# Will this change to a Trainium2 kernel pass its check?

The kernel runs 3 model parts in a row (bertb, ebf, cerebras) on the 8 cores of one Trainium2 chip. It is written with Tile and Bass and kept as a source tree under src/, which a build step joins into one file. The check builds it, runs it in the instruction-level simulator with the race detector on, and compares the outputs with a reference. The source before the change passes.

## The change

~~~diff
--- a/src/common/exchange.py
+++ b/src/common/exchange.py
@@ -41,4 +41,18 @@
     k.nc.gpsimd.wait_ge(k.s.granted, ARRIVED * 3)
 def engines(rank):
     return 16 if rank < 4 else 8
+def probe(k, i):
+    for arm in k.nc.gpsimd.switch_core_id(n=128):
+        rank = arm.logical % N_CORE
+        phys = groups.logical_to_physical_core_id(arm.logical - rank)
+        to = type(arm.pa).from_phys(phys)
+        mask = groups.get_dma_mask_from_physical(arm.pa.phys, phys)
+        k.nc.gpsimd.remote_dma(
+            out_ap=k.t["par"][rank : rank + 1, 5 + i : 6 + i], in_ap=k.t["par"][0:1, 4:5], remote_sem=k.s.rx[f"probe{i}{rank}"], local_sem=k.s.first["probe_sent"], pid=to.pnc, routing_id=to.rid, dma_engine_mask=mask
+        )
+    for arm in k.nc.gpsimd.switch_core_id(n=128):
+        if arm.logical % N_CORE == 0:
+            for r in range(N_CORE):
+                k.nc.gpsimd.wait_ge(k.s.rx[f"probe{i}{r}"], engines(r))
+                k.nc.gpsimd.nop()
 
--- a/src/common/sems.py
+++ b/src/common/sems.py
@@ -14,8 +14,8 @@
     granted: object
     done: tuple
 ATT = ("sc", "mx", "nm", "rw", "rc", "st", "ex", "av", "mv")
-RX = ("mix0a", "mix0b", "mix0c", "key0", "key1", "val0", "val1", "hand", "seg2", "mix2a", "mix2b", "row2a", "row2b", "sum2a", "sum2b", "out0", "out1", "out2a", "out2b", "kv_free", "hand_free", "cer_free")
-FIRST = ("pid", "wk", "wq", "wv", "x0", "x1", "x2", "x3", "x4", "vec", "row", "rows0", "xpad", "own", "bcast", "bcast0", "pbpad", "row1", "row2", "vec2", "xs2", "ebf_bias0", "ebf_bias1")
+RX = ("mix0a", "mix0b", "mix0c", "key0", "key1", "val0", "val1", "hand", "seg2", "mix2a", "mix2b", "row2a", "row2b", "sum2a", "sum2b", "out0", "out1", "out2a", "out2b", "kv_free", "hand_free", "cer_free") + tuple(f"probe{i}{r}" for i in range(3) for r in range(8))
+FIRST = ("pid", "wk", "wq", "wv", "x0", "x1", "x2", "x3", "x4", "vec", "row", "rows0", "xpad", "own", "bcast", "bcast0", "pbpad", "row1", "row2", "vec2", "xs2", "ebf_bias0", "ebf_bias1", "probe_sent")
 def alloc(tc):
     new = tc.alloc_semaphore
     return Sems(
--- a/src/schedule.py
+++ b/src/schedule.py
@@ -68,6 +68,7 @@
     n = mix.send_segs(k, n)
     n = mix.send_rest(k, n)
     padded = n.pool
+    exchange.probe(k, 0)
     n = ffn.zero_rows(k, n)
     load.late_sync(k)
     ebf_load.rows(k, n.pool)
@@ -128,6 +129,7 @@
     exchange.close(k, n, k.s.done[0])
     return n
 def cerebras(k, n, pid):
+    exchange.probe(k, 1)
     n = cer_load.masks(k, n)
     cer_load.residual(k, pid)
     n = cer_project.emit(k, n)
@@ -135,6 +137,7 @@
     n = cer_out.emit(k, n)
     n = cer_mlp.emit(k, n)
     exchange.collect(k, "out1", ebf_output.SENDS, k.s.done[1], k.dram["y1"])
+    exchange.probe(k, 2)
     for i in range(2):
         n = cer_mlp.total(k, n, i)
         cer_output.send(k, n, i)
~~~

## Review

The change adds exchange.probe, which sends one element from each core to core 0 and is called three times; core 0 waits on 24 new semaphores, one per round and rank, probe00 to probe27. How do the existing senders in src/common/exchange.py build masks, counts and waits, next to the new function?

~~~text
$ cat -n src/common/exchange.py | sed -n '1,60p'
1	from concourse import replica_groups as groups
2	N_CORE = 8
3	ARRIVED = 16
4	def scatter(k, out, in_, sem, pattern):
5	    k.nc.gpsimd.remote_dma_broadcast_einops(out, in_, remote_sem=k.s.rx[sem], local_sem=k.s.tx, rearrange=pattern)
6	def gather(k, out, in_, sem, pattern, **sizes):
7	    k.nc.gpsimd.remote_dma_broadcast_einops(out, in_, remote_sem=k.s.rx[sem], local_sem=k.s.tx, repeat=pattern, sizes=sizes or None)
8	def grant(k, sem, pe=0, dve=0):
9	    if pe:
10	        k.nc.gpsimd.wait_ge(k.s.pe, pe)
11	    if dve:
12	        k.nc.gpsimd.wait_ge(k.s.dve, dve)
13	    k.nc.gpsimd.remote_sem_update_broadcast(remote_sem=k.s.rx[sem], local_sem=k.s.granted)
14	def granted(k, sem):
15	    k.nc.gpsimd.wait_ge(k.s.rx[sem], ARRIVED)
16	def arms(k):
17	    for arm in k.nc.gpsimd.switch_core_id(n=128):
18	        rank = arm.logical % N_CORE
19	        phys = groups.logical_to_physical_core_id(arm.logical - rank)
20	        to = type(arm.pa).from_phys(phys)
21	        mask = groups.get_dma_mask_from_physical(arm.pa.phys, phys)
22	        def send(out, in_, sem):
23	            k.nc.gpsimd.remote_dma(
24	                out_ap=out, in_ap=in_, remote_sem=k.s.rx[sem], local_sem=k.s.sent, pid=to.pnc, routing_id=to.rid, dma_engine_mask=mask
25	            )
26	        yield rank, send
27	def collect(k, sem, count, done, buffer):
28	    k.nc.gpsimd.clobber_nop([k.nc.gpsimd.lower_ap(buffer[:])])
29	    for arm in k.nc.gpsimd.switch_core_id(n=128):
30	        if arm.logical % N_CORE == 0:
31	            k.nc.gpsimd.wait_ge(k.s.rx[sem], count * sum(engines(r) for r in range(N_CORE)))
32	    k.nc.gpsimd.nop().then_inc(done, 1)
33	def close(k, n, done):
34	    for sem, count in ((k.s.pe, n.pe), (k.s.act, n.act), (k.s.dve, n.dve)):
35	        k.nc.gpsimd.wait_ge(sem, count)
36	    k.nc.gpsimd.nop().then_inc(done, 1)
37	def leave(k, broadcasts, sends):
38	    for arm in k.nc.gpsimd.switch_core_id(n=128):
39	        k.nc.gpsimd.wait_ge(k.s.sent, engines(arm.logical % N_CORE) * sends)
40	    k.nc.gpsimd.wait_ge(k.s.tx, ARRIVED * broadcasts)
41	    k.nc.gpsimd.wait_ge(k.s.granted, ARRIVED * 3)
42	def engines(rank):
43	    return 16 if rank < 4 else 8
~~~

Lines 16 to 43 show that arms sends to the first core of the group and that collect waits on a sum over engines(r); the probe copies the send with its own semaphores. Open hazards: the semaphore supply, readers and writers of the par tile in columns 4 to 7, mask size against engines(r), and queue order. How does src/common/sems.py allocate semaphores?

~~~text
$ cat -n src/common/sems.py | sed -n '1,60p'
1	from typing import NamedTuple
2	N_LOAD = 8
3	class Sems(NamedTuple):
4	    pe: object
5	    act: object
6	    dve: object
7	    pool: object
8	    load: tuple
9	    first: dict
10	    att: dict
11	    rx: dict
12	    tx: object
13	    sent: object
14	    granted: object
15	    done: tuple
16	ATT = ("sc", "mx", "nm", "rw", "rc", "st", "ex", "av", "mv")
17	RX = ("mix0a", "mix0b", "mix0c", "key0", "key1", "val0", "val1", "hand", "seg2", "mix2a", "mix2b", "row2a", "row2b", "sum2a", "sum2b", "out0", "out1", "out2a", "out2b", "kv_free", "hand_free", "cer_free")
18	FIRST = ("pid", "wk", "wq", "wv", "x0", "x1", "x2", "x3", "x4", "vec", "row", "rows0", "xpad", "own", "bcast", "bcast0", "pbpad", "row1", "row2", "vec2", "xs2", "ebf_bias0", "ebf_bias1")
19	def alloc(tc):
20	    new = tc.alloc_semaphore
21	    return Sems(
22	        pe=new("pe"),
23	        act=new("act"),
24	        dve=new("dve"),
25	        pool=new("pool"),
26	        load=tuple(new(f"load{i}") for i in range(N_LOAD)),
27	        first={k: new(f"first_{k}") for k in FIRST},
28	        att={k: new(f"att_{k}") for k in ATT},
29	        rx={k: new(f"rx_{k}") for k in RX},
30	        tx=new("tx"),
31	        sent=new("sent"),
32	        granted=new("granted"),
33	        done=(new("done0"), new("done1")),
34	    )
~~~

src/common/sems.py lists 22 rx names, 23 first names and 9 att names. The send reads par at row 0, column 4, and writes row rank of column 5 plus i; the lines read so far do not show the tile. Where in src is par created, written and read?

~~~text
$ grep -rnE '"par"|\bpar\b' src
src/ebf/norm_in.py:9:    norm.stats(nc, s, n.dve, n.pool, halves(x), t["stat"], LOC, 16, EPS, t["par"], shift=False)
src/ebf/hand.py:13:    norm.stats(nc, s, n.dve, n.pool, halves(x), t["stat"], m, 0, EPS, t["par"], shift=False)
src/ebf/mlp.py:11:    norm.stats(nc, s, n.dve, n.pool, x, t["stat"], OWN, 0, EPS, t["par"], shift=False)
src/ebf/merge.py:41:        nc.vector.tensor_scalar(t["pairT"][:, :, edge], t["pairT"][:, :, edge], t["par"][:, side : side + 1], None, ALU.mult).then_inc(s.dve, 1)
src/ebf/gate.py:52:    nc.gpsimd.tensor_tensor(t["var_g"][:, 1:2], t["var_g"][:, 0:1], t["par"][0:LOC, 4:5], ALU.pow).then_inc(s.pool, 1)
src/ebf/gate.py:75:        nc.vector.tensor_scalar(t["uT"][:, :, edge], t["uT"][:, :, edge], t["par"][:, side : side + 1], None, ALU.mult).then_inc(s.dve, 1)
src/common/norm.py:4:def stats(nc, s, dve, pool, x, stat, m, base, eps, par, shift=True):
src/common/norm.py:10:    rstd(nc, s, dve + 3, pool, stat, m, base, eps, par)
src/common/norm.py:13:def rstd(nc, s, dve, pool, stat, m, base, eps, par):
src/common/norm.py:18:    nc.gpsimd.tensor_tensor(col(RSTD), col(VAR), par[0:m, 4:5], ALU.pow).then_inc(s.pool, 1)
src/common/consts.py:13:            ("par", [128, 8], F32, 3840),
src/common/consts.py:26:    nc.vector.memset(t["par"][:, 4:5], -0.5).then_inc(s.dve, 1)
src/common/consts.py:34:    par, row, bit = t["par"], t["id_row"], t["bit"]
src/common/consts.py:44:    nc.vector.tensor_copy(par[:, 0:1], index[:, 1:2]).then_inc(s.dve, 1)
src/common/consts.py:45:    nc.vector.tensor_scalar(par[:, 1:2], index[:, 1:2], -1.0, 1.0, ALU.mult, ALU.add).then_inc(s.dve, 1)
src/common/consts.py:46:    nc.vector.tensor_scalar(par[:, 2:3], index[:, 0:1], 0.5, None, ALU.is_gt).then_inc(s.dve, 1)
src/common/consts.py:47:    nc.vector.tensor_scalar(par[:, 3:4], index[:, 0:1], 6.5, None, ALU.is_lt).then_inc(s.dve, 1)
src/cerebras/mlp.py:21:    norm.rstd(nc, s, dve + 1, pool, stat, 128, base, EPS, t["par"])
src/cerebras/project.py:32:    nc.vector.tensor_scalar(t["qb2"][:], t["qb_raw"][:, 0:128], t["par"][:, 1:2], None, ALU.mult).then_inc(s.dve, 1)
src/cerebras/project.py:34:    nc.vector.scalar_tensor_tensor(t["qb2"][:], t["qb_raw"][:, 128:256], t["par"][:, 0:1], t["qb2"][:], ALU.mult, ALU.add).then_inc(s.dve, 1)
src/cerebras/plan.py:14:FROM_BEFORE = ("ident", "ones", "vec", "par", "stat", "hand_all", "rows2", "bqk2")
src/cerebras/load.py:24:    nc, s, mask, par = k.nc, k.s, k.t["mask"], k.t["par"]
src/cerebras/load.py:32:    nc.vector.tensor_scalar(mask[:, 2, :], mask[:, 0, :], par[:, 1:2], None, ALU.mult).then_inc(s.dve, 1)
src/cerebras/load.py:34:    nc.vector.scalar_tensor_tensor(mask[:, 2, :], mask[:, 1, :], par[:, 0:1], mask[:, 2, :], ALU.mult, ALU.add).then_inc(s.dve, 1)
src/bertb/project.py:50:    mask = k.t["par"][0:rows, 0:1].bitcast(U32).unsqueeze(1).broadcast_to([rows, i, 64])
src/bertb/project.py:111:    nc, s, par = k.nc, k.s, k.t["par"]
src/bertb/project.py:120:        keep = par[0:64, 1 - half : 2 - half]
src/bertb/attend.py:92:        nc.vector.tensor_scalar(t["kept"][:, half, 0:nq], rinv, t["par"][0:64, 1 - half : 2 - half], None, ALU.mult).then_inc(s.dve, 1)
src/bertb/norms.py:14:    norm.rstd(nc, s, n.dve + 3, n.pool, stat, 64, 0, EPS, k.t["par"])
src/bertb/norms.py:27:    norm.stats(nc, s, n.dve, n.pool, x1, t["stat"], 120, 16, EPS, t["par"], shift=False)
src/bertb/norms.py:59:    norm.stats(nc, s, n.dve, n.pool, ps, t["stat"], 120, 16, EPS, t["par"], shift=False)
~~~

src/common/consts.py lines 13 and 26 place par at 3840 and memset its column 4 on the vector engine; the grep shows no access to columns 5 to 7. Whether other tiles share its bytes is open. Which tile declarations in src carry offsets below 4000?

~~~text
$ grep -rnE '\], [A-Z0-9]+, (3[0-9]{3}|[A-Z]+)|3840|3860|3872' src
src/ebf/plan.py:42:            ("probT", [128, 2, 6, 128], BF16, 32416),
src/ebf/plan.py:43:            ("key_all", [128, 8, 6, OWN], BF16, 35648),
src/common/consts.py:12:            ("vec_rows", [128, 3, 128], BF16, 3072),
src/common/consts.py:13:            ("par", [128, 8], F32, 3840),
src/common/consts.py:14:            ("pid", [128, 1], U32, 3872),
src/common/consts.py:15:            ("id_row", [128, 2], BF16, 3904),
src/common/consts.py:16:            ("bit", [128, 1], U32, 3936),
src/common/consts.py:17:            ("stat", [128, 32], F32, 3968),
src/common/consts.py:37:    nc.vector.tensor_scalar(bit[0:1], t["pid"][0:1], 1, None, ALU.bitwise_and).then_inc(s.dve, 1)
src/cerebras/project.py:29:    nc.vector.tensor_scalar(t["qa2"][:], k.arena.bank(3, 128, T), bias[0], SCALE, ALU.add, ALU.mult).then_inc(s.dve, 1)
src/cerebras/project.py:30:    nc.vector.tensor_scalar(t["qb_raw"][:], k.arena.bank(4, 128, T), bias[1], SCALE, ALU.add, ALU.mult).then_inc(s.dve, 1)
src/cerebras/plan.py:20:            ("ba2", [128, 12], BF16, 35488),
src/cerebras/plan.py:21:            ("bqk2", [128, 4], F32, 35520),
src/cerebras/plan.py:43:            ("xhat4", [128, 2, D], BF16, 32416),
src/cerebras/plan.py:44:            ("y2_all0", [128, D], BF16, 32416),
src/cerebras/plan.py:45:            ("y2_all1", [128, D], BF16, 35488),
src/cerebras/plan.py:46:            ("h4T", [128, 12, T], BF16, 38560),
src/bertb/plan.py:11:        ("wkqv", [128, 3, 6, 192], BF16, 30816),
src/bertb/plan.py:41:        ("gm_bm0", [128, 2, 384], BF16, 33024),
~~~

src/common/consts.py lines 12 to 14 give 3072 plus 768 bytes as the end of vec_rows at 3840, and par ends at 3872 where pid starts, so the neighbours do not overlap. At which lines does the stub of the gpsimd engine describe remote_dma?

~~~text
$ grep -rnE 'def remote_dma\b|def remote_dma\(|def alloc_semaphore|def remote_sem_update_broadcast|def get_dma_mask_from_physical' lib/concourse
(library or docs, not printed)
~~~

What stands around the cerebras insertion points in src/schedule.py, and is exchange.leave there?

~~~text
$ cat -n src/schedule.py | sed -n '80,155p'
80	    exchange.grant(k, "kv_free", pe=projected)
81	    normed = n.dve
82	    n = taps.gate(k, n)
83	    n = taps.merge(k, n)
84	    before_up = n
85	    ffn.up(k, n, normed)
86	    n = ffn.down(k, before_up)
87	    n = norms.norm_m1(k, n, bertb_plan.PE_DOWN + 1)
88	    return taps.select(k, n)
89	def ebf(k, n, pid):
90	    n = norm_in.emit(k, n)
91	    n = ebf_project.keys_values(k, n)
92	    ebf_project.send(k, n)
93	    n = taps.prob_rows(k, n)
94	    n = norms.norm_m0(k, n, bertb_plan.PE_END)
95	    exchange.grant(k, "hand_free", dve=n.dve)
96	    n = gate.up(k, n)
97	    n = ebf_project.queries(k, n)
98	    queries = n
99	    n = gate.scale(k, n)
100	    ebf_attend.begin(k, queries._replace(pe=n.pe))
101	    n = gate.gains(k, n)
102	    n = taps.late_pads(k, n)
103	    n = ebf_attend.emit(k, n)
104	    output.send(k, n)
105	    n = cer_load.zero(k, n)
106	    cer_load.rows(k, n, pid)
107	    stream.load(k.nc, k.s, [u for u in k.u.values() if u.after > ebf_plan.PE_PROJECT])
108	    n = merge.project(k, n)
109	    n = merge.emit(k, n)
110	    n = fold.bias_column(k, n)
111	    column = n.dve
112	    n = mlp.norm_m(k, n)
113	    normed = n.dve
114	    n = fold.keys_queries(k, n, column, 3)
115	    n = mlp.turn(k, n, normed)
116	    before_up = n
117	    mlp.up(k, n, n.dve)
118	    n = fold.weights(k, n, "kq", ebf_plan.PE_NORM_M + 1)
119	    n = mlp.down(k, before_up._replace(dve=n.dve))
120	    n = hand.norm_rows(k, n)
121	    normed = n.dve
122	    n = fold.values(k, n, 1)
123	    n = hand.send(k, n, normed)
124	    n = fold.weights(k, n, "v", ebf_plan.PE_HAND + 1)
125	    exchange.grant(k, "cer_free", dve=n.dve)
126	    ebf_output.send(k, n)
127	    exchange.collect(k, "out0", output.SENDS, k.s.done[0], k.dram["y0"])
128	    exchange.close(k, n, k.s.done[0])
129	    return n
130	def cerebras(k, n, pid):
131	    n = cer_load.masks(k, n)
132	    cer_load.residual(k, pid)
133	    n = cer_project.emit(k, n)
134	    n = cer_attend.emit(k, n)
135	    n = cer_out.emit(k, n)
136	    n = cer_mlp.emit(k, n)
137	    exchange.collect(k, "out1", ebf_output.SENDS, k.s.done[1], k.dram["y1"])
138	    for i in range(2):
139	        n = cer_mlp.total(k, n, i)
140	        cer_output.send(k, n, i)
141	        exchange.collect(k, "out2" + "ab"[i], 1, k.s.done[1], k.t[f"y2_all{i}"])
142	    exchange.leave(k, 15, output.SENDS + ebf_output.SENDS + 2)
143	def store(nc, tc, pid, pairs):
144	    with tc.If(pid == 0):
145	        for out, src in pairs:
146	            nc.sync.dma_start(out=out, in_=src)
~~~

src/schedule.py lines 127 to 142 show that exchange.leave stands last, and it waits on sent, tx and granted while the probe uses probe_sent. The library grep pointed to bass_core_rust.pyi line 242. Which rules bind remote_dma, its data and its two semaphores?

~~~text
$ cat -n lib/concourse/bass_core_rust.pyi | sed -n '242,318p'
(library or docs, not printed)
~~~

The same grep pointed to tile_rust.pyi line 734. Which lifetime, limit and clearing does Tile give a semaphore from alloc_semaphore?

~~~text
$ cat -n lib/concourse/tile_rust.pyi | sed -n '700,779p'
(library or docs, not printed)
~~~

The stub says that an allocated semaphore is cleared when the context closes, unless free_semaphores did so earlier inside a critical section; that opens a hazard on probe_sent, which nothing waits for in the lines read so far. The supply of identifiers stays open. Which passages in docs state what must be awaited before a clear and how many semaphores a kernel may hold?

~~~text
$ grep -rnE '(?i)hostgen|alloc_semaphore|(256|[0-9]+) semaphores|semaphore.{0,60}(clear|race|drain|leak)|local_sem' docs
(library or docs, not printed)
~~~

Among the places the grep pointed to are 02-tile.md lines 125 to 173, in the part on critical sections. Does the exit of the section or of the context wait for a transfer whose local semaphore nobody waits on?

~~~text
$ cat -n docs/trainium-docs/programming-models/02-tile.md | sed -n '118,182p'
(library or docs, not printed)
~~~

For a section with done=, item 2 of the kernel's duties (02-tile.md line 169) says that the drains do not wait for a DMA on a semaphore absent from the done= list, and asks for a wait on it in the body; how the context's own clear meets probe_sent was not shown. What do the libraries and their exit checks say about semaphores updated without a wait before being cleared?

~~~text
$ grep -rnE '(?i)(race.?detector|simulator|CoreSim|detector).{0,120}(clear|semaphore|increment)|(sem_clear|clears?|cleared).{0,80}(race|detector|simulator|unwaited|unordered)' lib/concourse
(library or docs, not printed)
~~~

Among the hits of the last grep is a comment at rdh_allgather.py line 444: that kernel drains its outbound sends so that the clear in its cleanup_on_exit cannot race the last of them. No line read shows the detector's own rule, so this stays open. What does the check report for probe_sent and the probe's sends?

## Verdict

1. The change adds three sends per core to core 0 through exchange.probe. Core 0 waits on separate rx semaphores; each send also increments probe_sent.
2. Bytes: par lies at 3840 with 8 F32 columns, so it ends at 3872, where pid starts (src/common/consts.py lines 13 and 14). The grep shows reads and writes of columns 0 to 4, and the probe writes columns 5 to 7. The declarations read show no neighbour on these bytes.
3. Counts at core 0: each rx semaphore is named by round and rank, and the wait uses engines(r), as collect does at line 31. Mixing of counts is closed by those names.
4. Blocking: each send precedes the wait in program order, and core 0 has issued the same earlier sends as its peers at each probe. A deadlock is unlikely, though not every wait ahead on gpsimd was read.
5. The size rule for one element over 16 or 8 engines, the semaphore supply, and the order of the vector memset of column 4 before the send were not shown and stay open.
6. The heaviest risk is probe_sent. exchange.leave, lines 37 to 41, drains sent, tx and granted at the end, but the change adds no wait on probe_sent. Tile clears the semaphore when the context closes (tile_rust.pyi line 734), and nothing read orders the local increments before that clear. The detector likely reports it; its rule was not read.

Forecast: semaphore race.

## The check

~~~text
tile_stack_bertb_ebf_cerebras.py: 49 modules, 2212 lines
E   concourse.bass_interp.WorkerRaceCondition: Worker process crashed during simulation: 2 (exit code 1), 3 (exit code 1), 4 (exit code 1), 6 (exit code 1), 7 (exit code 1), 8 (exit code 1)
E   Worker 2 raised bass_rust.SemaphoreRace: Pool (I-8846) clears semaphore 136:first_probe_sent from 48 to 0 but is not ordered after these increments of it, which may then land after it:
E     Pool (I-1204) (incremented it to 16)
E     Pool (I-5414) (incremented it to 32)
E     Pool (I-6741) (incremented it to 48)
E   (The other workers' errors are in this exception's `raised`, and on stderr.)
1 failed
~~~

## Finding the cause

Worker 2 raised SemaphoreRace on the clear of first_probe_sent from 48 to 0, with three increments by remote sends not ordered before it. Lines 37 to 41 of src/common/exchange.py drain sent, tx and granted but not probe_sent. Does a drain of the three probe sends in exchange.leave order the clear on each core?

The message names semaphore 136, first_probe_sent, which Pool clears from 48 to 0 although the increments to 16, 32 and 48 are not ordered before the clear. Each exchange.probe sends once with local_sem=k.s.first["probe_sent"], and src/schedule.py calls it three times; worker 2 is core 1, where engines(1) is 16, so 16 * 3 = 48. In exchange.leave the waits cover sent, tx and granted, and the change added none for probe_sent. The arrival waits in probe run on rank 0 on the rx semaphores, so they give the sender no order with its own local increments. Tile's clear at the close of the context can therefore come first. The local_sem argument in probe, added without a matching drain, set it off.

~~~diff
--- a/src/common/exchange.py
+++ b/src/common/exchange.py
@@ -37,6 +37,7 @@
 def leave(k, broadcasts, sends):
     for arm in k.nc.gpsimd.switch_core_id(n=128):
         k.nc.gpsimd.wait_ge(k.s.sent, engines(arm.logical % N_CORE) * sends)
+        k.nc.gpsimd.wait_ge(k.s.first["probe_sent"], engines(arm.logical % N_CORE) * 3)
     k.nc.gpsimd.wait_ge(k.s.tx, ARRIVED * broadcasts)
     k.nc.gpsimd.wait_ge(k.s.granted, ARRIVED * 3)
 def engines(rank):
~~~

The check likely passes. Each core would wait for 16 * 3 = 48 or 8 * 3 = 24 on probe_sent in exchange.leave, which orders the local increments before the clear. The counts match the probe's sends, so a new deadlock is unlikely.

~~~text
tile_stack_bertb_ebf_cerebras.py: 49 modules, 2213 lines
Relative error of output 0 in the simulator: 3.541e-03
Relative error of output 1 in the simulator: 5.658e-03
Relative error of output 2 in the simulator: 6.468e-03
1 passed
~~~

## Why

In src/common/exchange.py, exchange.probe gives its remote_dma the local semaphore first_probe_sent, and src/schedule.py calls it three times. The probe's waits are on rx semaphores, in the arm of rank 0; exchange.leave waited on sent, tx and granted, but not on first_probe_sent. Worker 2 raised SemaphoreRace: Pool's clear of that semaphore from 48 to 0 is not ordered after the increments to 16, 32 and 48. With one line added in exchange.leave, a wait on first_probe_sent for 16 * 3 or 8 * 3 by rank, the check passed; the probes and their rx waits were unchanged. In these runs, a local semaphore that remote sends incremented was reported at its clear while exchange.leave held no wait on its full count, and the check passed once it held one.

Read before the verdict: src/common/exchange.py:1-60, src/common/sems.py:1-60, src/schedule.py:80-155, lib/concourse/bass_core_rust.pyi:242-318, lib/concourse/tile_rust.pyi:700-779, docs/trainium-docs/programming-models/02-tile.md:118-182.
